# Will this change to a Trainium2 kernel pass its check?

The kernel runs 3 model parts in a row (fastc, vitl, phimoe) on the 8 cores of one Trainium2 chip. It is written with Tile and Bass and kept as a source tree under src/, which a build step joins into one file. The check builds it, runs it in the instruction-level simulator with the race detector on, and compares the outputs with a reference. The source before the change passes.

## The change

~~~diff
--- a/src/common/arena.py
+++ b/src/common/arena.py
@@ -1,7 +1,7 @@
 from src.common.base import F32, P
 KB = 1024
 SLOTS, SLOT_BYTES = 14, 8 * KB
-PLAN = (("const", 13 * KB), ("rows", 11 * KB), ("ring", SLOTS * SLOT_BYTES), ("keep", 14 * KB), ("left", 19 * KB), ("right", 22 * KB))
+PLAN = (("const", 12 * KB), ("rows", 11 * KB), ("ring", SLOTS * SLOT_BYTES), ("keep", 14 * KB), ("left", 19 * KB), ("right", 23 * KB))
 BANK = 2 * KB
 SIZE = {"dt.bfloat16": 2, "dt.float32": 4}
 class Zone:
--- a/src/common/exchange.py
+++ b/src/common/exchange.py
@@ -1,16 +1,22 @@
 from src.common.base import CORES
 GROUP = [list(range(CORES))]
-def scatter(kit, *sets):
-    return _run(kit, sets, "rearrange")
-def gather(kit, *sets):
-    return _run(kit, sets, "repeat")
-def _run(kit, sets, form):
-    tc, waits = kit.tc, []
-    with tc.collective(replica_groups=GROUP, sems=len(sets), shared_outs=[move[0] for moves in sets for move in moves]) as cc:
-        for sem, moves in zip(cc.sems, sets):
-            total = 0
-            for dst, dst_dims, src, src_dims in moves:
-                total += cc.remote_dma_broadcast_einops(dst, src, remote_sem=sem, sizes={"R": CORES, "S": CORES}, **{form: f"R {src_dims} -> S {dst_dims}"})
-            waits.append(cc.wait_inc(sem, total, acquire=[move[0] for move in moves]))
-    return waits
+class Opened:
+    def __init__(self, kit, buffers, sets=1, **options):
+        self.context = kit.tc.collective(replica_groups=GROUP, sems=sets, shared_outs=buffers, **options)
+        self.cc = self.context.__enter__()
+    def close(self):
+        self.context.__exit__(None, None, None)
+def scatter(kit, *sets, opened=None):
+    _run(kit, sets, "rearrange", opened)
+def gather(kit, *sets, opened=None):
+    _run(kit, sets, "repeat", opened)
+def _run(kit, sets, form, opened):
+    opened = opened or Opened(kit, [move[0] for moves in sets for move in moves], len(sets))
+    cc = opened.cc
+    for sem, moves in zip(cc.sems, sets):
+        total = 0
+        for dst, dst_dims, src, src_dims in moves:
+            total += cc.remote_dma_broadcast_einops(dst, src, remote_sem=sem, sizes={"R": CORES, "S": CORES}, **{form: f"R {src_dims} -> S {dst_dims}"})
+        cc.wait_inc(sem, total, acquire=[move[0] for move in moves])
+    opened.close()
 
--- a/src/common/rank0.py
+++ b/src/common/rank0.py
@@ -1,28 +1,30 @@
 from concourse.libnrt import ArmIdentity
 from concourse.replica_groups import get_cc_xor_peer_info
 from src.common.base import CORES, POOL
-from src.common.exchange import GROUP
+from src.common.exchange import Opened
 ARMS = 128
 def route(logical):
     return get_cc_xor_peer_info(logical, logical % CORES)
-def collect(kit, *sets, then=None, engines=(POOL,), stream=None):
-    tc = kit.tc
-    wholes = [whole for moves in sets for _, whole, _ in moves]
-    with tc.collective(replica_groups=GROUP, sems=len(sets), shared_outs=wholes, alternate_barrier_sems=True, stream=stream) as cc:
-        for arm in tc.SwitchCoreId(list(engines), n=ARMS):
-            rank = arm.logical % CORES
-            if not rank:
-                cc.wait_entry_barrier(synchronizes=[])
-            for sem, moves in zip(cc.sems, sets):
-                if rank:
-                    way = route(arm.logical)
-                    for place, _, part in moves:
-                        cc.remote_dma(place(rank), part, remote_sem=sem, pid=way.peer_pid, routing_id=way.peer_routing_id, dma_engine_mask=way.peer_dma_mask)
-                else:
-                    chip = [ArmIdentity(k, n=ARMS).logical for k in range(ARMS)]
-                    mates = [core for core in chip if core // CORES == arm.logical // CORES and core % CORES]
-                    count = len(moves) * sum(route(core).peer_dma_mask.bit_count() for core in mates)
-                    cc.wait_inc(sem, count, acquire=[whole for _, whole, _ in moves])
-            if then and not rank:
-                then()
+def meet(kit, wholes, sets=1, stream=None):
+    return Opened(kit, wholes, sets, alternate_barrier_sems=True, stream=stream)
+def collect(kit, *sets, then=None, engines=(POOL,), stream=None, opened=None):
+    opened = opened or meet(kit, [whole for moves in sets for _, whole, _ in moves], len(sets), stream)
+    cc = opened.cc
+    for arm in kit.tc.SwitchCoreId(list(engines), n=ARMS):
+        rank = arm.logical % CORES
+        if not rank:
+            cc.wait_entry_barrier(synchronizes=[])
+        for sem, moves in zip(cc.sems, sets):
+            if rank:
+                way = route(arm.logical)
+                for place, _, part in moves:
+                    cc.remote_dma(place(rank), part, remote_sem=sem, pid=way.peer_pid, routing_id=way.peer_routing_id, dma_engine_mask=way.peer_dma_mask)
+            else:
+                chip = [ArmIdentity(k, n=ARMS).logical for k in range(ARMS)]
+                mates = [core for core in chip if core // CORES == arm.logical // CORES and core % CORES]
+                count = len(moves) * sum(route(core).peer_dma_mask.bit_count() for core in mates)
+                cc.wait_inc(sem, count, acquire=[whole for _, whole, _ in moves])
+        if then and not rank:
+            then()
+    opened.close()
 
--- a/src/phimoe/finish.py
+++ b/src/phimoe/finish.py
@@ -6,8 +6,8 @@
 class Finish:
     def __init__(self, kit, env, big, zone):
         self.kit, self.env, self.big, self.zone = kit, env, big, zone
-        self.every = big.tile("p_every_o", [P, 8, C.KC * N], BF, at=4096)
     def clear(self):
+        self.every = self.big.tile("p_every_o", [P, 8, C.KC * N], BF, at=4096)
         self.kit.nc.gpsimd.memset(self.every[:], 0.0)
     def product(self, mixed, tiles):
         kit, nc, stream = self.kit, self.kit.nc, self.env.stream
--- a/src/phimoe/last.py
+++ b/src/phimoe/last.py
@@ -1,5 +1,5 @@
 from src.common.base import BF, F32, P, Act, Alu
-from src.common.exchange import gather
+from src.common.exchange import Opened, gather
 from src.phimoe import config as C
 from src.vitl.config import SLOPE
 UP, DOWN, TOTAL = 2, 3, 2
@@ -7,12 +7,15 @@
 class Last:
     def __init__(self, kit, env, vit, big, small):
         self.kit, self.env, self.vit, self.big, self.small = kit, env, vit, big, small
+        self.every = big.tile("l_every", [P, 8, KC, C.B], BF, at=0)
+        self.opened = Opened(kit, [self.every[:]])
     def send(self, h, x):
         kit, nc = self.kit, self.kit.nc
         mine = self.small.tile("l_mine", [P, KC, C.B], BF)
         nc.vector.tensor_copy(mine[:], h[:, :, P - C.B :])
-        self.every = self.big.tile("l_every", [P, 8, KC, C.B], BF, at=0)
-        gather(kit, [(self.every[:], "p R k c", mine[:], "p k c")])
+        gather(kit, [(self.every[:], "p R k c", mine[:], "p k c")], opened=self.opened)
+        self.parts = self.big.tile("l_parts", [P, 8, KC * C.B], BF, at=4096)
+        self.opened = Opened(kit, [self.parts[:]])
         self.x = self.small.tile("l_x", [P, KC * P], BF)
         nc.scalar.activation(out=self.x[:], in_=x[:], func=Act.Copy, scale=SLOPE)
     def up(self):
@@ -38,8 +41,7 @@
                 nc.tensor.matmul(out[:, c, :], lhsT=w, rhs=self.hid[:, k, :], start=False, stop=k == 3)
         part = self.small.tile("l_part", [P, KC * C.B], BF)
         nc.vector.tensor_scalar(out=part[:], in0=out[:].rearrange("p k c -> p (k c)"), scalar1=1.0 / SLOPE, scalar2=None, op0=Alu.mult)
-        self.parts = self.big.tile("l_parts", [P, 8, KC * C.B], BF, at=0)
-        gather(kit, [(self.parts[:], "p R c", part[:], "p c")])
+        gather(kit, [(self.parts[:], "p R c", part[:], "p c")], opened=self.opened)
         env.stream.arrival(self.parts, self.parts[0:1, 0, 0:1])
     def total(self):
         kit, nc = self.kit, self.kit.nc
--- a/src/phimoe/layer.py
+++ b/src/phimoe/layer.py
@@ -48,19 +48,20 @@
     env.stream.done("kpast")
 def beside_mlp(kit, env, vit, x):
     arena = kit.arena
-    low, big, small = arena.right.part(0, 10 * 1024), arena.right.part(14 * 1024, 8 * 1024), arena.keep.part(0, 8 * 1024)
+    low, big, small = arena.right.part(0, 10 * 1024), arena.right.part(14400, 8 * 1024), arena.keep.part(0, 8 * 1024)
     late = arena.right.part(10 * 1024, 4 * 1024)
     keys, env.y1 = env.keys, low.tile("l_y1", [P, 8, C.B], BF)
     last, norm, qkv = Last(kit, env, vit, big, small), Norm(kit, env, small), Qkv(kit, env, small)
     attn, end = Attention(kit, env, late, small), Finish(kit, env, big, small)
     return {
         0: [lambda: last.send(vit.h, x)],
-        2: [attn.clear, end.clear],
+        2: [attn.clear],
         8: [last.up],
         10: [last.down],
         15: [last.total],
         16: [norm.center],
         17: [norm.scale],
+        18: [end.clear],
         19: [norm.apply],
         20: [lambda: qkv.project(norm.h, range(0, 3))],
         21: [lambda: qkv.project(norm.h, range(3, 5)), lambda: qkv.value(norm.h)],
--- a/src/vitl/layer.py
+++ b/src/vitl/layer.py
@@ -1,6 +1,6 @@
 from src.common.base import BF, POOL, SP, P, Act, Env
 from src.common.consts import load_bias, load_column, load_row
-from src.common.rank0 import collect
+from src.common.rank0 import collect, meet
 from src.common.warm import load_table, spread_row
 from src.vitl import config as C
 from src.vitl.attn import attention
@@ -29,14 +29,20 @@
         spread_row(kit, env.b_down[:], env.row_down, 6, "b_down")
         meanwhile()
     x = attention(kit, env, y0, arena.left.restart(), keep, at_exchange)
+    steps = beside(x)
     start(kit, env, x, arena.left.restart())
-    steps = beside(x)
     full = arena.ring.tile("y1_full", [P, 8, C.D], BF, at=8 * 1024)
-    mlp(kit, env, arena.left, arena.keep, steps, lambda y1, half: publish_y1(kit, full, y1, half))
-def publish_y1(kit, full, y1, half):
-    nc, cols = kit.nc, slice(half * 512, (half + 1) * 512)
-    rows = kit.outs[1][:, :].rearrange("(r p) c -> p r c", p=P)
-    nc.sync.dma_start(out=rows[:, 0, cols], in_=y1[:, cols])
-    store = lambda: nc.sync.dma_start(out=rows[:, 1:8, cols], in_=full[:, 1:8, cols])
-    collect(kit, [(lambda r: full[:, r, cols], full[:, :, cols], y1[:, cols])], then=store, engines=(POOL, SP), stream=f"y1{half}")
+    mlp(kit, env, arena.left, arena.keep, steps, Publisher(kit, full))
+class Publisher:
+    def __init__(self, kit, full):
+        self.kit, self.full = kit, full
+    def meet(self, half):
+        cols = slice(half * 512, (half + 1) * 512)
+        self.opened = meet(self.kit, [self.full[:, :, cols]], stream=f"y1{half}")
+    def send(self, y1, half):
+        kit, nc, full, cols = self.kit, self.kit.nc, self.full, slice(half * 512, (half + 1) * 512)
+        rows = kit.outs[1][:, :].rearrange("(r p) c -> p r c", p=P)
+        nc.sync.dma_start(out=rows[:, 0, cols], in_=y1[:, cols])
+        store = lambda: nc.sync.dma_start(out=rows[:, 1:8, cols], in_=full[:, 1:8, cols])
+        collect(kit, [(lambda r: full[:, r, cols], full[:, :, cols], y1[:, cols])], then=store, engines=(POOL, SP), opened=self.opened)
 
--- a/src/vitl/mlp.py
+++ b/src/vitl/mlp.py
@@ -13,7 +13,7 @@
     nc.gpsimd.tensor_scalar(out=env.bias[:], in0=twice[:, bass.ds(kit.pid * 4, 32)], scalar1=C.SLOPE, scalar2=None, op0=Alu.mult)
     env.xb = zone.tile("vm_xb", [P, C.D], F32)
     nc.vector.tensor_tensor(out=env.xb[:], in0=x[:], in1=env.b_down[:], op=Alu.add)
-def mlp(kit, env, zone, keep, beside, half_done):
+def mlp(kit, env, zone, keep, beside, publisher):
     nc, stream, arena = kit.nc, env.stream, kit.arena
     y1 = keep.tile("y1", [P, C.D], BF, at=12 * 1024)
     hid = zone.tile("vm_hid", [P, 32, P], BF)
@@ -24,7 +24,7 @@
     def finish(half):
         part = slice(half * 512, (half + 1) * 512)
         nc.vector.scalar_tensor_tensor(out=y1[:, part], in0=ys[half][:], scalar=1.0 / C.SLOPE, in1=env.xb[:, part], op0=Alu.mult, op1=Alu.add)
-        half_done(y1, half)
+        publisher.send(y1, half)
     with kit.tc.manual_schedule(engines={kit.PE}):
         for m in range(32 + LAG):
             if m < 32:
@@ -33,6 +33,8 @@
                 for c in range(C.KC):
                     nc.tensor.matmul(pre[:], lhsT=up[:, c, (m % 4) * P : (m % 4 + 1) * P], rhs=env.h[:, c, :], start=c == 0, stop=c == C.KC - 1)
                 nc.scalar.activation(out=hid[:, m, :], in_=pre[:], func=Act.Silu, scale=C.SLOPE, bias=env.bias[:, m : m + 1])
+            if m == 31:
+                publisher.meet(0)
             if m >= LAG:
                 down(m - LAG, 0)
                 if m - LAG < 8:
@@ -49,6 +51,7 @@
         stream.done("vu7")
         stream.refill()
         finish(0)
+        publisher.meet(1)
         for m in range(8, 32):
             down(m, 1)
             for step in beside.get(25 + m, ()):
~~~

## Review

The diff moves the l_every allocation of Last into its __init__ in src/phimoe/last.py and beside(x) ahead of start in src/vitl/layer.py, and shifts big to offset 14400 of the right region. Which tiles do beside_mlp and the functions near it place, at which offsets, and in which step does each run?

~~~text
$ cat -n src/phimoe/layer.py | sed -n '1,80p'
1	from src.common.base import BF, F32, P, Alu, Env
2	from src.common.consts import load_row, signed_swap
3	from src.phimoe import config as C
4	from src.phimoe.attn import Attention
5	from src.phimoe.finish import Finish
6	from src.phimoe.last import Last
7	from src.phimoe.norm import Norm
8	from src.phimoe.qkv import Qkv
9	from src.phimoe.weights import columns
10	from src.vitl.config import SLOPE
11	from concourse import bass
12	def prepare(kit, stream, const, temp):
13	    nc, ident = kit.nc, kit.ident
14	    env = Env()
15	    env.stream = stream
16	    env.cols = columns(kit).load(const, temp, 6, nc.gpsimd)
17	    env.swap = signed_swap(kit, const, 64, "swap64")
18	    own = temp.tile("p_own32", [64, C.MINE], F32)
19	    nc.vector.reduce_sum(out=own[:], in_=ident[0:64, 0:64].rearrange("p (b g) -> p b g", g=C.G), axis=kit.X)
20	    env.own = const.tile("p_own", [64, C.MINE], BF)
21	    nc.vector.tensor_copy(env.own[:], own[:])
22	    env.mean, env.ones32 = const.tile("p_mean", [P, P], BF), const.tile("p_ones32", [C.B, P], F32)
23	    nc.gpsimd.memset(env.mean[:], 1.0 / 1024)
24	    nc.gpsimd.memset(env.ones32[:], 1.0)
25	    env.ident32 = const.tile("p_ident32", [C.B, C.B], F32)
26	    nc.gpsimd.tensor_copy(env.ident32[:], ident[0 : C.B, 0 : C.B])
27	    flags, flag = temp.tile("p_flags", [P, 8], F32), const.tile("p_flag", [P, 1], F32)
28	    nc.gpsimd.memset(flags[:], 0.0)
29	    nc.gpsimd.memset(flags[:, 7:8], 1.0)
30	    nc.gpsimd.tensor_copy(flag[:], flags[:, bass.ds(kit.pid, 1)])
31	    env.only7, env.flag_row = const.tile("p_only7", [P, C.B], BF), const.tile("p_flag_row", [1, C.B], BF)
32	    nc.gpsimd.tensor_scalar(out=env.only7[:], in0=ident[:, P - C.B :], scalar1=flag[:], scalar2=None, op0=Alu.mult)
33	    nc.gpsimd.tensor_scalar(out=env.flag_row[:], in0=kit.ones[0:1, 0 : C.B], scalar1=flag[0:1, :], scalar2=None, op0=Alu.mult)
34	    row = load_row(kit, temp, "p_row_down", kit.ins["vitl_b_down"], nc.gpsimd)
35	    env.row17 = const.tile("p_row17", [1, 1024], BF)
36	    nc.gpsimd.tensor_scalar(out=env.row17[:], in0=row[:], scalar1=SLOPE, scalar2=None, op0=Alu.mult)
37	    return env
38	def turn_keys(kit, env):
39	    nc = kit.nc
40	    env.keys = kit.arena.rows.restart().tile("p_keys", [P, C.MINE, C.S + 1], BF)
41	    past = env.stream.get("kpast")[:].rearrange("p (n e) -> p n e", e=P)
42	    for i in range(C.MINE // 2):
43	        out = kit.arena.bank(f"kt{i}", [P, 2, C.S], F32, (2, 3, 4, 5, 0, 1)[i % 6])
44	        for k in range(2):
45	            for s in range(2):
46	                nc.tensor.matmul(out[:, k, s * P : (s + 1) * P], lhsT=past[:, 4 * i + 2 * k + s, :], rhs=kit.ident[:], start=True, stop=True)
47	        nc.vector.tensor_copy(env.keys[:, 2 * i : 2 * i + 2, 0 : C.S], out[:])
48	    env.stream.done("kpast")
49	def beside_mlp(kit, env, vit, x):
50	    arena = kit.arena
51	    low, big, small = arena.right.part(0, 10 * 1024), arena.right.part(14 * 1024, 8 * 1024), arena.keep.part(0, 8 * 1024)
52	    late = arena.right.part(10 * 1024, 4 * 1024)
53	    keys, env.y1 = env.keys, low.tile("l_y1", [P, 8, C.B], BF)
54	    last, norm, qkv = Last(kit, env, vit, big, small), Norm(kit, env, small), Qkv(kit, env, small)
55	    attn, end = Attention(kit, env, late, small), Finish(kit, env, big, small)
56	    return {
57	        0: [lambda: last.send(vit.h, x)],
58	        2: [attn.clear, end.clear],
59	        8: [last.up],
60	        10: [last.down],
61	        15: [last.total],
62	        16: [norm.center],
63	        17: [norm.scale],
64	        19: [norm.apply],
65	        20: [lambda: qkv.project(norm.h, range(0, 3))],
66	        21: [lambda: qkv.project(norm.h, range(3, 5)), lambda: qkv.value(norm.h)],
67	        22: [lambda: qkv.rotate(keys, attn.diagonal())],
68	        23: [lambda: attn.scores(keys)],
69	        26: [attn.turn],
70	        27: [lambda: attn.mix(qkv.v)],
71	        29: [lambda: end.product(attn.mixed, range(0, 8))],
72	        30: [lambda: end.product(attn.mixed, range(8, 16)), end.send],
73	        64: [end.total],
74	    }
~~~

The lines show low at 0 to 10240, late at 10240 to 14336 and big from 14*1024 of the right region, with end.clear moved by the diff from step 2 to 18. From the PLAN hunk: how does src/common/arena.py place zones, and what guards a full const zone of 12 KB or a tile placed at a given offset?

~~~text
$ cat -n src/common/arena.py | sed -n '1,65p'
1	from src.common.base import F32, P
2	KB = 1024
3	SLOTS, SLOT_BYTES = 14, 8 * KB
4	PLAN = (("const", 13 * KB), ("rows", 11 * KB), ("ring", SLOTS * SLOT_BYTES), ("keep", 14 * KB), ("left", 19 * KB), ("right", 22 * KB))
5	BANK = 2 * KB
6	SIZE = {"dt.bfloat16": 2, "dt.float32": 4}
7	class Zone:
8	    def __init__(self, pool, name, start, size):
9	        self.pool, self.name, self.start, self.size, self.used, self.most = pool, name, start, size, 0, 0
10	    def tile(self, name, shape, dtype, at=None):
11	        width = SIZE[str(dtype)]
12	        for n in shape[1:]:
13	            width *= n
14	        at = self.used if at is None else at
15	        end = at + (width + 31) // 32 * 32
16	        assert end <= self.size, f"zone {self.name}: {name} ends at {end} of {self.size}"
17	        self.used = max(self.used, end)
18	        self.most = max(self.most, self.used)
19	        return self.pool.tile(list(shape), dtype, name=name, offset=self.start + at)
20	    def restart(self, at=0):
21	        self.used = at
22	        return self
23	    def part(self, start, size):
24	        assert start + size <= self.size
25	        return Zone(self.pool, f"{self.name}+{start}", self.start + start, size)
26	class Arena:
27	    def __init__(self, sbuf, psum):
28	        self.psum, self.zones, at = psum, {}, 0
29	        for name, size in PLAN:
30	            self.zones[name] = Zone(sbuf, name, at, size)
31	            at += size
32	    def __getattr__(self, name):
33	        return self.zones[name]
34	    def bank(self, name, shape, dtype, bank):
35	        return self.psum.tile(list(shape), dtype, name=name, offset=bank * BANK)
36	    def banks(self, name, shape, dtype, numbers):
37	        return [self.bank(f"{name}{i}", shape, dtype, n) for i, n in enumerate(numbers)]
~~~

The layer lines show that the steps reach send, up, down and total of Last. From the diff of src/phimoe/last.py: which bytes of big do l_every and l_parts take, who reads l_every, and does any other tile of Last lie in big?

~~~text
$ cat -n src/phimoe/last.py | sed -n '1,62p'
1	from src.common.base import BF, F32, P, Act, Alu
2	from src.common.exchange import gather
3	from src.phimoe import config as C
4	from src.vitl.config import SLOPE
5	UP, DOWN, TOTAL = 2, 3, 2
6	KC = 8
7	class Last:
8	    def __init__(self, kit, env, vit, big, small):
9	        self.kit, self.env, self.vit, self.big, self.small = kit, env, vit, big, small
10	    def send(self, h, x):
11	        kit, nc = self.kit, self.kit.nc
12	        mine = self.small.tile("l_mine", [P, KC, C.B], BF)
13	        nc.vector.tensor_copy(mine[:], h[:, :, P - C.B :])
14	        self.every = self.big.tile("l_every", [P, 8, KC, C.B], BF, at=0)
15	        gather(kit, [(self.every[:], "p R k c", mine[:], "p k c")])
16	        self.x = self.small.tile("l_x", [P, KC * P], BF)
17	        nc.scalar.activation(out=self.x[:], in_=x[:], func=Act.Copy, scale=SLOPE)
18	    def up(self):
19	        kit, nc = self.kit, self.kit.nc
20	        w = self.env.stream.get("vu0")[:].rearrange("p (k n) -> p k n", k=8)
21	        pre = kit.arena.bank("l_pre", [P, 4, C.B], F32, UP)
22	        for m in range(4):
23	            for c in range(KC):
24	                nc.tensor.matmul(pre[:, m, :], lhsT=w[:, c, m * P : (m + 1) * P], rhs=self.every[:, 7, c, :], start=c == 0, stop=c == KC - 1)
25	        self.hid = self.small.tile("l_hid", [P, 4, C.B], BF)
26	        for m in range(4):
27	            nc.scalar.activation(out=self.hid[:, m, :], in_=pre[:, m, :], func=Act.Silu, scale=SLOPE, bias=self.vit.bias[:, m : m + 1])
28	    def down(self):
29	        kit, nc, env = self.kit, self.kit.nc, self.env
30	        halves = [env.stream.get(key)[:].rearrange("p (k n) -> p k n", k=8) for key in ("vl0", "vr0")]
31	        out = kit.arena.bank("l_down", [P, KC, C.B], F32, DOWN)
32	        for c in range(KC):
33	            cols = slice(c * P, (c + 1) * P)
34	            nc.tensor.matmul(out[:, c, :], lhsT=self.x[:, cols], rhs=env.only7[:], start=True, stop=False)
35	            nc.tensor.matmul(out[:, c, :], lhsT=env.row17[:, cols], rhs=env.flag_row[:], start=False, stop=False)
36	            for k in range(4):
37	                w = halves[c // 4][:, k, c % 4 * P : (c % 4 + 1) * P]
38	                nc.tensor.matmul(out[:, c, :], lhsT=w, rhs=self.hid[:, k, :], start=False, stop=k == 3)
39	        part = self.small.tile("l_part", [P, KC * C.B], BF)
40	        nc.vector.tensor_scalar(out=part[:], in0=out[:].rearrange("p k c -> p (k c)"), scalar1=1.0 / SLOPE, scalar2=None, op0=Alu.mult)
41	        self.parts = self.big.tile("l_parts", [P, 8, KC * C.B], BF, at=0)
42	        gather(kit, [(self.parts[:], "p R c", part[:], "p c")])
43	        env.stream.arrival(self.parts, self.parts[0:1, 0, 0:1])
44	    def total(self):
45	        kit, nc = self.kit, self.kit.nc
46	        out = kit.arena.bank("l_total", [P, KC, C.B], F32, TOTAL)
47	        for r in range(8):
48	            nc.tensor.matmul(out[:], lhsT=kit.ident[:], rhs=self.parts[:, r, :], start=r == 0, stop=r == 7)
49	        nc.vector.tensor_copy(self.env.y1[:], out[:])
~~~

The arena lines show parts placed at start plus offset, with only the end asserted; l_every goes to 0 of big and l_parts moves from 0 to 4096. From the diff of src/phimoe/finish.py: how large is p_every_o, what does its exchange use, and how does it follow l_parts?

~~~text
$ cat -n src/phimoe/finish.py | sed -n '1,60p'
1	from src.common.base import BF, F32, P
2	from src.common.rank0 import collect
3	from src.phimoe import config as C
4	OUT, SUM, Y = 2, 3, (2, 7, 4, 5)
5	N = C.MINE
6	class Finish:
7	    def __init__(self, kit, env, big, zone):
8	        self.kit, self.env, self.big, self.zone = kit, env, big, zone
9	        self.every = big.tile("p_every_o", [P, 8, C.KC * N], BF, at=4096)
10	    def clear(self):
11	        self.kit.nc.gpsimd.memset(self.every[:], 0.0)
12	    def product(self, mixed, tiles):
13	        kit, nc, stream = self.kit, self.kit.nc, self.env.stream
14	        if 0 in tiles:
15	            self.out = kit.arena.bank("p_o", [P, C.KC, N], F32, OUT)
16	        wo = [stream.get(f"po{i}")[:].rearrange("p (k n) -> p k n", k=2) for i in range(2)]
17	        heads = mixed[:].rearrange("p (b g) -> p g b", g=C.G)
18	        for t in tiles:
19	            for g in range(C.G):
20	                nc.tensor.matmul(self.out[:, t, :], lhsT=wo[g // 2][:, g % 2, t * P : (t + 1) * P], rhs=heads[:, g, :], start=g == 0, stop=g == C.G - 1)
21	    def send(self):
22	        kit, nc = self.kit, self.kit.nc
23	        self.env.stream.done("po0", "po1")
24	        self.part = self.zone.restart().tile("p_part_o", [P, C.KC * N], BF)
25	        nc.vector.tensor_copy(self.part[:], self.out[:].rearrange("p t b -> p (t b)"))
26	        collect(kit, [(lambda r: self.every[:, r, :], self.every[:], self.part[:])], stream="y2")
27	    def total(self):
28	        kit, nc, env = self.kit, self.kit.nc, self.env
29	        both = kit.arena.bank("p_sum", [P, 2, C.KC, N], F32, SUM)
30	        for s in range(2):
31	            for h in range(4):
32	                nc.tensor.matmul(both[:, s, :, :], lhsT=kit.ident[:], rhs=self.every[:, 2 * h + s, :] if h or s else self.part[:], start=h == 0, stop=h == 3)
33	        y = self.zone.tile("p_ysum", [P, C.KC, C.B], BF)
34	        nc.vector.tensor_copy(y[:].rearrange("p t (s b) -> p s t b", s=2), both[:])
35	        y2 = self.big.tile("p_y2", [C.B, C.D], BF, at=0)
36	        for n in range(4):
37	            out = kit.arena.bank(f"p_y{n}", [C.B, 512], F32, Y[n])
38	            for k in range(4):
39	                t, cols = 4 * n + k, slice(k * P, (k + 1) * P)
40	                nc.tensor.matmul(out[:, cols], lhsT=y[:, t, :], rhs=kit.ident[:], start=True, stop=False)
41	                nc.tensor.matmul(out[:, cols], lhsT=env.y1[:, t % 8, :], rhs=kit.ident[:], start=False, stop=True)
42	            copy = nc.scalar.copy if n % 2 else nc.vector.tensor_copy
43	            copy(y2[:, n * 512 : (n + 1) * 512], out[:])
44	        nc.sync.dma_start(out=kit.outs[2][:, :], in_=y2[:])
~~~

The Last lines give tile shapes in C.B and KC. From the arena hunk: which lines across src take the right, left, const or rows zones, open collectives, or set the sizes C.B and N, so that offsets and neighbours can be worked out?

~~~text
$ grep -rnE 'arena\.(right|const|rows|keep|left)|^B\b|^B,|^[A-Z, ]*\bB\b.* = |^N = |^N,|scatter\(|gather\(|collect\(|tc\.collective|mlp\(|priority|manual_schedule|tile_pool|Env\(\)' src
src/vitl/layer.py:12:    env = Env()
src/vitl/layer.py:21:    keep = arena.right.restart()
src/vitl/layer.py:22:    qkv(kit, env, y0, arena.left.restart(), keep, rest)
src/vitl/layer.py:28:        env.b_down = arena.rows.tile("v_b_down", [P, C.D], BF, at=8704)
src/vitl/layer.py:31:    x = attention(kit, env, y0, arena.left.restart(), keep, at_exchange)
src/vitl/layer.py:32:    start(kit, env, x, arena.left.restart())
src/vitl/layer.py:35:    mlp(kit, env, arena.left, arena.keep, steps, lambda y1, half: publish_y1(kit, full, y1, half))
src/vitl/layer.py:41:    collect(kit, [(lambda r: full[:, r, cols], full[:, :, cols], y1[:, cols])], then=store, engines=(POOL, SP), stream=f"y1{half}")
src/vitl/mlp.py:16:def mlp(kit, env, zone, keep, beside, half_done):
src/vitl/mlp.py:28:    with kit.tc.manual_schedule(engines={kit.PE}):
src/vitl/attn.py:23:    scatter(kit, [(mine[:], "p R c", mixed[:], "p S c")])
src/vitl/qkv.py:39:    scatter(kit, [(env.q[:], "p R c", sends["q"][:], "p S c"), (env.k[:], "p R c", sends["k"][:], "p S c")])
src/vitl/qkv.py:49:    scatter(kit, [(env.v[:, :, 2 : 2 + 2 * C.E], "p R c", send[:], "p S c")])
src/schedule.py:17:    with tc.sbuf_pool(name="sbuf", bufs=1) as sbuf, tc.psum_pool(name="psum", bufs=1) as psum, tc.manual_schedule(engines={PE, POOL, DVE, ACT}):
src/schedule.py:22:        env = fastc.begin(kit, stream, arena.const, arena.right, arena.keep)
src/schedule.py:26:            others.append(vitl.prepare(kit, stream, arena.const, arena.right))
src/schedule.py:27:            others.append(phimoe.prepare(kit, stream, arena.const, arena.right))
src/schedule.py:30:        vitl.run(kit, vit, y0, rest, publish, lambda: phimoe.turn_keys(kit, phi), lambda x: phimoe.beside_mlp(kit, phi, vit, x))
src/common/rank0.py:8:def collect(kit, *sets, then=None, engines=(POOL,), stream=None):
src/common/rank0.py:11:    with tc.collective(replica_groups=GROUP, sems=len(sets), shared_outs=wholes, alternate_barrier_sems=True, stream=stream) as cc:
src/common/consts.py:6:    nc, zone = kit.nc, kit.arena.const
src/common/exchange.py:3:def scatter(kit, *sets):
src/common/exchange.py:5:def gather(kit, *sets):
src/common/exchange.py:9:    with tc.collective(replica_groups=GROUP, sems=len(sets), shared_outs=[move[0] for moves in sets for move in moves]) as cc:
src/phimoe/config.py:1:B, D, E, S, G = 32, 2048, 128, 256, 4
src/phimoe/layer.py:14:    env = Env()
src/phimoe/layer.py:40:    env.keys = kit.arena.rows.restart().tile("p_keys", [P, C.MINE, C.S + 1], BF)
src/phimoe/layer.py:49:def beside_mlp(kit, env, vit, x):
src/phimoe/layer.py:51:    low, big, small = arena.right.part(0, 10 * 1024), arena.right.part(14 * 1024, 8 * 1024), arena.keep.part(0, 8 * 1024)
src/phimoe/layer.py:52:    late = arena.right.part(10 * 1024, 4 * 1024)
src/phimoe/last.py:15:        gather(kit, [(self.every[:], "p R k c", mine[:], "p k c")])
src/phimoe/last.py:42:        gather(kit, [(self.parts[:], "p R c", part[:], "p c")])
src/phimoe/finish.py:5:N = C.MINE
src/phimoe/finish.py:26:        collect(kit, [(lambda r: self.every[:, r, :], self.every[:], self.part[:])], stream="y2")
src/phimoe/qkv.py:4:N = C.MINE
src/fastc/layer.py:17:    env = Env()
src/fastc/layer.py:21:    env.rows = {"f1": load_bias(kit, kit.arena.rows, "row_f1", kit.ins["fastc_b_f1down"], kit.nc.scalar)}
src/fastc/layer.py:31:    env.row_qk = zero_rows(kit, kit.arena.rows, "row_qk", 2 * C.D)
src/fastc/layer.py:38:        env.rows[key] = load_bias(kit, kit.arena.rows, "row_" + key, ins["fastc_" + name], nc.gpsimd)
src/fastc/layer.py:42:    env.half_bias = kit.arena.const.tile("half_bias", [P, C.KC], F32)
(57 lines in all)
~~~

The layer lines show the right zone parts; the vitl hunk moves beside(x) ahead of start. From that hunk: what does the attention of src/vitl/attn.py place in the right and keep zones, and when are those tiles read last relative to the new buffers of Last?

~~~text
$ cat -n src/vitl/attn.py | sed -n '1,75p'
1	from src.common.attend import Shape, attend
2	from src.common.base import BF, F32, P, Alu
3	from src.common.exchange import scatter
4	from src.common.project import down
5	from src.common.warm import warm
6	from src.vitl import config as C
7	OUT = (0, 1)
8	ORDER = [("fill", 0), ("neg", 0), ("pv", 0), ("fill", 1), ("put", 0), ("back", 0), ("put", 1)]
9	def attention(kit, env, y0, zone, keep, meanwhile):
10	    nc, q, k, v = kit.nc, env.q, env.k, env.v
11	    part = lambda h: slice(C.E * h, C.E * h + C.E)
12	    mixed = keep.tile("v_mixed", [P, 8, P], BF)
13	    halves = lambda lo, hi: [[(0, lo, hi), (1, lo, hi)]]
14	    shape = Shape(
15	        name="va", heads=[0, C.E], q_tiles=8, k_tiles=8, scale=0.125, order=ORDER, early=[], warm=0, filler=0,
16	        fills=halves(0, 512) + halves(512, 1024), stacks=[[(0, range(4)), (1, range(4))], [(0, range(4, 8)), (1, range(4, 8))]],
17	        q=lambda h, j: q[part(h), j, :], raw=lambda h, j: q[part(h), j, :], keys=lambda h: k[part(h)].rearrange("p r c -> p (r c)"), k=lambda h, i: k[part(h), i, :],
18	        value=lambda h, i: v[:, i, 1 + 65 * h : 66 + 65 * h], row=None,
19	        values=lambda out: out[:, 1:129].rearrange("p (h e) -> p h e", h=2), sums=lambda out: out[:, 0:130:129], tiles=[q, k, v, mixed, env.bv],
20	    )
21	    attend(kit, shape, zone, lambda j: mixed[:, j, :], env.bv[:])
22	    mine = keep.tile("v_mine", [P, 8, P], BF)
23	    scatter(kit, [(mine[:], "p R c", mixed[:], "p S c")])
24	    warm(kit, 3, 7, "vo")
25	    meanwhile()
26	    env.stream.arrival(mine, mine[0:1, 0, 0:1])
27	    env.stream.refill()
28	    x = keep.tile("v_x1", [P, C.D], F32)
29	    for s in range(2):
30	        w = env.stream.get(f"vo{s}")[:].rearrange("p (k n) -> p k n", k=8)
31	        y = kit.arena.bank(f"vo_y{s}", [P, 512], F32, OUT[s])
32	        down(kit, [[(y[:], None)]], lambda c, _: mine[:, c, :], lambda c: w[:, c, :], 8, env.row_o[:, s * 512 : (s + 1) * 512])
33	        nc.vector.tensor_tensor(out=x[:, s * 512 : (s + 1) * 512], in0=y[:], in1=y0[:], op=Alu.add)
34	    env.stream.done("vo0", "vo1")
35	    env.stream.refill()
36	    return x
~~~

The attention lines show v_mixed, v_mine and the F32 v_x1 taken from keep, which src/vitl/layer.py:21 sets to the restarted right zone; C.B is 32, so l_every fills 4096 bytes. From that keep: which tiles does src/vitl/qkv.py place before them, and so where does v_x1 end against 14400?

~~~text
$ cat -n src/vitl/qkv.py | sed -n '1,56p'
1	from src.common.base import BF, F32, P, Act, Alu
2	from src.common.exchange import scatter
3	from src.common.norm import affine, normalize
4	from src.common.warm import warm
5	from src.vitl import config as C
6	NORM, QK, V = 0, (1, 2, 3, 4), (5, 6)
7	SLOT = 2 * C.E + 4
8	def hidden(kit, env, y0, zone):
9	    nc, cols = kit.nc, env.cols
10	    z = zone.tile("v_z", [P, 512], BF)
11	    normalize(kit, zone, y0[:], z[:], C.EPS, "vn")
12	    warm(kit, 8, 5, "vn")
13	    turned = kit.arena.bank("v_zt", [P, C.HALF, P], F32, NORM)
14	    for c in range(C.HALF):
15	        nc.tensor.matmul(turned[:, c, :], lhsT=z[:, c * P : (c + 1) * P], rhs=kit.ident[:], start=True, stop=True)
16	    h = zone.tile("v_h", [P, C.KC, P], BF)
17	    for c in range(C.KC):
18	        affine(kit, nc.scalar if c < C.HALF else nc.vector, h[:, c, :], turned[:, c % C.HALF, :], cols("g_a", c), cols("b_a", c))
19	    return h
20	def qkv(kit, env, y0, zone, keep, between):
21	    nc, cols, stream, arena = kit.nc, env.cols, env.stream, kit.arena
22	    env.q, env.k, env.v = keep.tile("vq", [P, 8, P], BF), keep.tile("vk", [P, 8, P], BF), keep.tile("vv", [P, 8, SLOT], BF)
23	    nc.gpsimd.memset(env.v[:], 1.0)
24	    h = hidden(kit, env, y0, zone)
25	    sends, i = {}, 0
26	    for n in "qk":
27	        sends[n] = zone.tile("s_" + n, [P, 8, P], BF)
28	        for m in range(8):
29	            w = stream.get(f"v{n}{m // 4}")[:].rearrange("p (k n) -> p k n", k=8)
30	            out = arena.bank(f"{n}ps{m}", [P, P], F32, QK[i % 4])
31	            i += 1
32	            for c in range(C.KC):
33	                nc.tensor.matmul(out[:], lhsT=w[:, c, (m % 4) * P : (m % 4 + 1) * P], rhs=h[:, c, :], start=c == 0, stop=c == C.KC - 1)
34	            if m % 2:
35	                nc.vector.tensor_scalar(out=sends[n][:, m, :], in0=out[:], scalar1=cols("b_" + n, m), scalar2=None, op0=Alu.add)
36	            else:
37	                nc.scalar.activation(out=sends[n][:, m, :], in_=out[:], func=Act.Identity, bias=cols("b_" + n, m))
38	        stream.done(f"v{n}0", f"v{n}1")
39	    scatter(kit, [(env.q[:], "p R c", sends["q"][:], "p S c"), (env.k[:], "p R c", sends["k"][:], "p S c")])
40	    between()
41	    send = zone.tile("s_v", [P, 8, P], BF)
42	    for s in range(2):
43	        w = stream.get(f"vv{s}")[:].rearrange("p (k n) -> p k n", k=8)
44	        out = arena.bank(f"vps{s}", [P, 512], F32, V[s])
45	        for c in range(C.KC):
46	            nc.tensor.matmul(out[:], lhsT=h[:, c, :], rhs=w[:, c, :], start=c == 0, stop=c == C.KC - 1)
47	        nc.scalar.copy(out=send[:, 4 * s : 4 * s + 4, :], in_=out[:].rearrange("p (a b) -> p a b", b=P))
48	    stream.done("vv0", "vv1")
49	    scatter(kit, [(env.v[:, :, 2 : 2 + 2 * C.E], "p R c", send[:], "p S c")])
~~~

The grep showed mlp and Env users and the exchanges. From the diff of src/vitl/mlp.py: what does start place and read, where on PE and Pool do the steps run relative to meet(0), finish(0) and meet(1), and is x still read after the new buffers?

~~~text
$ cat -n src/vitl/mlp.py | sed -n '1,66p'
1	from concourse import bass
2	from src.common.base import BF, F32, P, Act, Alu
3	from src.common.norm import normed
4	from src.vitl import config as C
5	NORM, PRE, OUT = (2, 3), (4, 5, 6), (0, 1)
6	ALL = slice(0, P)
7	LAG = 2
8	def start(kit, env, x, zone):
9	    nc, cols = kit.nc, env.cols
10	    env.h = normed(kit, zone, NORM, [lambda: x[:]], [[(ALL, ALL, ALL)]], P, C.KC, lambda c: cols("g_m", c), lambda c: cols("b_m", c), C.EPS, "vm", idle=((12, 7),))
11	    env.bias = zone.tile("vm_bias", [P, 32], F32)
12	    twice = cols.tile[:, cols.at["b_up"] : cols.at["b_up"] + 64]
13	    nc.gpsimd.tensor_scalar(out=env.bias[:], in0=twice[:, bass.ds(kit.pid * 4, 32)], scalar1=C.SLOPE, scalar2=None, op0=Alu.mult)
14	    env.xb = zone.tile("vm_xb", [P, C.D], F32)
15	    nc.vector.tensor_tensor(out=env.xb[:], in0=x[:], in1=env.b_down[:], op=Alu.add)
16	def mlp(kit, env, zone, keep, beside, half_done):
17	    nc, stream, arena = kit.nc, env.stream, kit.arena
18	    y1 = keep.tile("y1", [P, C.D], BF, at=12 * 1024)
19	    hid = zone.tile("vm_hid", [P, 32, P], BF)
20	    ys = [arena.bank(f"vm_y{s}", [P, 512], F32, OUT[s]) for s in range(2)]
21	    def down(m, half):
22	        w = stream.get(f"v{'lr'[half]}{m // 8 * 2}")[:].rearrange("p (k n) -> p k n", k=8)
23	        nc.tensor.matmul(ys[half][:], lhsT=hid[:, m, :], rhs=w[:, m % 8, :], start=m == 0, stop=m == 31)
24	    def finish(half):
25	        part = slice(half * 512, (half + 1) * 512)
26	        nc.vector.scalar_tensor_tensor(out=y1[:, part], in0=ys[half][:], scalar=1.0 / C.SLOPE, in1=env.xb[:, part], op0=Alu.mult, op1=Alu.add)
27	        half_done(y1, half)
28	    with kit.tc.manual_schedule(engines={kit.PE}):
29	        for m in range(32 + LAG):
30	            if m < 32:
31	                up = stream.get(f"vu{m // 4}")[:].rearrange("p (k n) -> p k n", k=8)
32	                pre = arena.bank(f"vm_pre{m}", [P, P], F32, PRE[m % 3])
33	                for c in range(C.KC):
34	                    nc.tensor.matmul(pre[:], lhsT=up[:, c, (m % 4) * P : (m % 4 + 1) * P], rhs=env.h[:, c, :], start=c == 0, stop=c == C.KC - 1)
35	                nc.scalar.activation(out=hid[:, m, :], in_=pre[:], func=Act.Silu, scale=C.SLOPE, bias=env.bias[:, m : m + 1])
36	            if m >= LAG:
37	                down(m - LAG, 0)
38	                if m - LAG < 8:
39	                    down(m - LAG, 1)
40	            for step in beside.get(m, ()) if m < 32 else ():
41	                step()
42	            if m % 4 == 3 and m >= 7:
43	                stream.done(f"vu{(m - 4) // 4}")
44	            if m >= LAG and (m - LAG) % 8 == 7:
45	                stream.done(f"vl{(m - LAG) // 8 * 2}")
46	            if m == 11:
47	                stream.done("vr0")
48	            stream.refill()
49	        stream.done("vu7")
50	        stream.refill()
51	        finish(0)
52	        for m in range(8, 32):
53	            down(m, 1)
54	            for step in beside.get(25 + m, ()):
55	                step()
56	        finish(1)
57	        for step in beside[64]:
58	            step()
~~~

The arena lines assert the end of a tile and of a part against the zone, and the diff cuts const to 12 KB. From const in the PLAN: which lines over src place tiles, in const and in the zones of phimoe, and what sizes do they ask for?

~~~text
$ grep -rnE '(const|zone|temp|late|small|low|rows|keep)\.(restart\(.*\)\.)?tile\(' src
src/vitl/layer.py:28:        env.b_down = arena.rows.tile("v_b_down", [P, C.D], BF, at=8704)
src/vitl/mlp.py:11:    env.bias = zone.tile("vm_bias", [P, 32], F32)
src/vitl/mlp.py:14:    env.xb = zone.tile("vm_xb", [P, C.D], F32)
src/vitl/mlp.py:18:    y1 = keep.tile("y1", [P, C.D], BF, at=12 * 1024)
src/vitl/mlp.py:19:    hid = zone.tile("vm_hid", [P, 32, P], BF)
src/vitl/attn.py:12:    mixed = keep.tile("v_mixed", [P, 8, P], BF)
src/vitl/attn.py:22:    mine = keep.tile("v_mine", [P, 8, P], BF)
src/vitl/attn.py:28:    x = keep.tile("v_x1", [P, C.D], F32)
src/vitl/qkv.py:10:    z = zone.tile("v_z", [P, 512], BF)
src/vitl/qkv.py:16:    h = zone.tile("v_h", [P, C.KC, P], BF)
src/vitl/qkv.py:22:    env.q, env.k, env.v = keep.tile("vq", [P, 8, P], BF), keep.tile("vk", [P, 8, P], BF), keep.tile("vv", [P, 8, SLOT], BF)
src/vitl/qkv.py:27:        sends[n] = zone.tile("s_" + n, [P, 8, P], BF)
src/vitl/qkv.py:41:    send = zone.tile("s_v", [P, 8, P], BF)
src/common/norm.py:9:    stats = zone.tile(name + "_st", [n, parts * 6], F32)
src/common/norm.py:12:    mv = zone.tile(name + "_mv", [n, 2], F32)
src/common/norm.py:14:    rs = zone.tile(name + "_rs", [n, 1], F32)
src/common/norm.py:18:        shift = zone.tile(name + "_nm", [n, 1], F32)
src/common/norm.py:33:    h = zone.tile(name + "_h", [128, chunks, width], BF)
src/common/norm.py:42:        z = zone.tile(f"{name}_z{t}", [x.shape[0], chunks * 128], BF)
src/common/consts.py:7:    kit.ident = zone.tile("ident", [P, P], BF)
src/common/consts.py:9:    kit.ones = zone.tile("ones", [P, 512], BF)
src/common/consts.py:11:    kit.first = zone.tile("first", [P, P], BF)
src/common/consts.py:15:    kit.scratch = zone.tile("scratch", [1, 1], F32)
src/common/consts.py:17:    kit.power = zone.tile("power", [P, 1], F32)
src/common/consts.py:21:    out = zone.tile(name, [P, P], BF)
src/common/consts.py:28:    t = zone.tile(name, [P, n], BF)
src/common/consts.py:36:    t = zone.tile(name, [1, math.prod(vector.shape)], BF)
src/common/consts.py:40:    t = zone.tile(name, [math.prod(vector.shape), 1], BF)
src/common/consts.py:55:        self.raw = temp.tile(self.name + "_raw", [self.n, P], BF)
src/common/consts.py:56:        self.tile, self.bank = zone.tile(self.name, [P, self.n], F32), bank
src/common/attend.py:18:    top = [zone.tile(f"{n}_top{i}", [P, fills], F32) for i in range(3)]
src/common/attend.py:19:    negm = [zone.tile(f"{n}_negm{i}", [P, heads], BF) for i in range(3)]
src/common/attend.py:20:    shift = [zone.tile(f"{n}_shift{i}", [P, P], BF) for i in range(2)] if heads == 2 else []
src/common/attend.py:21:    prob = [zone.tile(f"{n}_prob{i}", [P, heads * s.k_tiles, P], BF) for i in range(3)]
src/common/attend.py:22:    inv = [zone.tile(f"{n}_inv{i}", [P, heads], F32) for i in range(2)]
src/common/attend.py:23:    mix = [zone.tile(f"{n}_mix{i}", [P, heads * E], BF) for i in range(2)]
src/phimoe/norm.py:14:        self.c = zone.tile("n_c", [P, KC, C.B], BF)
src/phimoe/norm.py:16:        self.sq = zone.tile("n_sq", [P, KC, C.B], BF)
src/phimoe/norm.py:23:        v, rs = zone.tile("n_v", [C.B, 1], F32), zone.tile("n_rs", [C.B, 1], F32)
src/phimoe/norm.py:26:        self.diag = zone.tile("n_diag", [C.B, C.B], F32)
(93 lines in all)
~~~

The vitl lines put vq, vk, vv, v_mixed, v_mine and v_x1 at 2048+2048+2112+2048+2048+4096 = 14400, so big from 14400 clears v_x1 if E is 64. From y1_full in the ring at 8 KB in the diff: where are ring slots and the vu, vl, vr weights assigned, and what fills const?

~~~text
$ grep -rnE 'SLOTS|SLOT_BYTES|def (done|refill|get|arrival|columns)|"(vu|vl|vr)|f"v(u|l|r|\{)|\.most|const\.tile\(|\(kit, const|ring\.|full =|^E\b|^B, |E, |\.load\(' src
src/vitl/layer.py:14:    env.cols = columns(kit).load(const, temp, 7, nc.gpsimd)
src/vitl/layer.py:15:    env.row_o = load_bias(kit, const, "v_row_o", ins["vitl_b_o"], nc.gpsimd)
src/vitl/layer.py:16:    env.row_down = load_row(kit, const, "v_row_down", ins["vitl_b_down"], nc.gpsimd)
src/vitl/layer.py:17:    env.bv = load_column(kit, const, "v_bv", ins["vitl_b_v"], nc.gpsimd)
src/vitl/layer.py:34:    full = arena.ring.tile("y1_full", [P, 8, C.D], BF, at=8 * 1024)
src/vitl/mlp.py:5:NORM, PRE, OUT = (2, 3), (4, 5, 6), (0, 1)
src/vitl/mlp.py:13:    nc.gpsimd.tensor_scalar(out=env.bias[:], in0=twice[:, bass.ds(kit.pid * 4, 32)], scalar1=C.SLOPE, scalar2=None, op0=Alu.mult)
src/vitl/mlp.py:22:        w = stream.get(f"v{'lr'[half]}{m // 8 * 2}")[:].rearrange("p (k n) -> p k n", k=8)
src/vitl/mlp.py:26:        nc.vector.scalar_tensor_tensor(out=y1[:, part], in0=ys[half][:], scalar=1.0 / C.SLOPE, in1=env.xb[:, part], op0=Alu.mult, op1=Alu.add)
src/vitl/mlp.py:31:                up = stream.get(f"vu{m // 4}")[:].rearrange("p (k n) -> p k n", k=8)
src/vitl/mlp.py:35:                nc.scalar.activation(out=hid[:, m, :], in_=pre[:], func=Act.Silu, scale=C.SLOPE, bias=env.bias[:, m : m + 1])
src/vitl/mlp.py:43:                stream.done(f"vu{(m - 4) // 4}")
src/vitl/mlp.py:45:                stream.done(f"vl{(m - LAG) // 8 * 2}")
src/vitl/mlp.py:47:                stream.done("vr0")
src/vitl/mlp.py:49:        stream.done("vu7")
src/vitl/weights.py:10:        out += [Load(f"v{n}{s}", (0, (8, 512), w[:, :, s * 512 : (s + 1) * 512])) for s in range(2)]
src/vitl/weights.py:14:        mlp[f"vu{s}"] = Load(f"vu{s}", (0, (8, 512), up[:, :, bass.ds(block * 512, 512)]))
src/vitl/weights.py:19:            mlp[f"v{half}{s}"] = Load(f"v{half}{s}", *pieces)
src/vitl/weights.py:21:def columns(kit):
src/vitl/qkv.py:29:            w = stream.get(f"v{n}{m // 4}")[:].rearrange("p (k n) -> p k n", k=8)
src/vitl/qkv.py:38:        stream.done(f"v{n}0", f"v{n}1")
src/schedule.py:2:from src.common.base import ACT, DVE, PE, POOL, Kit
src/schedule.py:17:    with tc.sbuf_pool(name="sbuf", bufs=1) as sbuf, tc.psum_pool(name="psum", bufs=1) as psum, tc.manual_schedule(engines={PE, POOL, DVE, ACT}):
src/schedule.py:31:        print("SBUF bytes", {z.name: (z.most, z.size) for z in arena.zones.values()}, sum(n for _, n in PLAN))
src/common/base.py:8:PE, ACT, DVE, POOL, SP = EngineType.PE, EngineType.Activation, EngineType.DVE, EngineType.Pool, EngineType.SP
src/common/arena.py:3:SLOTS, SLOT_BYTES = 14, 8 * KB
src/common/arena.py:4:PLAN = (("const", 13 * KB), ("rows", 11 * KB), ("ring", SLOTS * SLOT_BYTES), ("keep", 14 * KB), ("left", 19 * KB), ("right", 22 * KB))
src/common/arena.py:9:        self.pool, self.name, self.start, self.size, self.used, self.most = pool, name, start, size, 0, 0
src/common/arena.py:18:        self.most = max(self.most, self.used)
src/common/flow.py:20:    def done(self, last, tiles):
src/common/stream.py:1:from src.common.arena import SLOTS
src/common/stream.py:14:    def arrival(self, tile, ap):
src/common/stream.py:16:    def refill(self, upto=None):
src/common/stream.py:17:        limit = min(len(self.loads), self.released + SLOTS, upto or len(self.loads))
src/common/stream.py:22:        tile = kit.arena.ring.tile(f"w{self.next}", [P, SLOT], BF, at=self.next % SLOTS * 2 * SLOT)
src/common/stream.py:43:    def get(self, key):
src/common/stream.py:45:    def done(self, *keys):
src/common/consts.py:61:        groups.load(engine, moves, [self.raw])
src/common/attend.py:3:E = 64
src/common/attend.py:52:                        inst = nc.tensor.matmul(turned[base : base + E, 0:P], lhsT=negm[j % 3][:, h : h + 1].to_broadcast([P, E]), rhs=kit.ident[:], start=True, stop=True)
(86 lines in all)
~~~

The grep showed w tiles at next % SLOTS * 2 * SLOT (src/common/stream.py:22) and y1_full at 8 KB, yet not which weight lies there. From that line: in which order do all loads enter the stream, so that the last tenants of y1_full's bytes can be set against publisher.meet(0) at m == 31?

~~~text
$ grep -rnE 'Load\(|loads|mlp\[|return.*mlp|for (s|n|key|i|half) in .*(s|\)|")\:$|weights\(|Stream\(|^SLOT|out \+=|out = \[' src
src/vitl/attn.py:29:    for s in range(2):
src/vitl/weights.py:6:def loads(kit):
src/vitl/weights.py:8:    for n in ("q", "k", "v", "o"):
src/vitl/weights.py:10:        out += [Load(f"v{n}{s}", (0, (8, 512), w[:, :, s * 512 : (s + 1) * 512])) for s in range(2)]
src/vitl/weights.py:12:    for s in range(8):
src/vitl/weights.py:14:        mlp[f"vu{s}"] = Load(f"vu{s}", (0, (8, 512), up[:, :, bass.ds(block * 512, 512)]))
src/vitl/weights.py:15:    for s in range(0, 8, 2):
src/vitl/weights.py:16:        for half in "lr":
src/vitl/weights.py:19:            mlp[f"v{half}{s}"] = Load(f"v{half}{s}", *pieces)
src/vitl/weights.py:20:    return out, mlp
src/vitl/qkv.py:7:SLOT = 2 * C.E + 4
src/vitl/qkv.py:26:    for n in "qk":
src/vitl/qkv.py:42:    for s in range(2):
src/schedule.py:6:from src.fastc.weights import loads as fastc_loads
src/schedule.py:8:from src.phimoe.weights import loads as phimoe_loads
src/schedule.py:10:from src.vitl.weights import loads as vitl_loads
src/schedule.py:12:def all_loads(kit):
src/schedule.py:13:    head, loads = vitl_loads(kit)
src/schedule.py:14:    loads |= phimoe_loads(kit)
src/schedule.py:15:    return fastc_loads(kit.ins) + head + [loads[key] for key in TAIL.split()]
src/schedule.py:20:        stream = Stream(kit, all_loads(kit))
src/common/norm.py:36:            for i in range(2):
src/common/arena.py:3:SLOTS, SLOT_BYTES = 14, 8 * KB
src/common/stream.py:3:SLOT = 4096
src/common/stream.py:9:    def __init__(self, kit, loads):
src/common/stream.py:10:        self.kit, self.loads = kit, loads
src/common/stream.py:17:        limit = min(len(self.loads), self.released + SLOTS, upto or len(self.loads))
src/common/stream.py:21:        kit, load = self.kit, self.loads[self.next]
src/common/stream.py:47:        while self.released < len(self.loads) and self.loads[self.released].key in self.finished:
src/common/attend.py:69:            for i in range(max(len(keys) for _, keys in group)):
src/common/attend.py:80:                for i in range(s.k_tiles):
src/phimoe/norm.py:37:        for half in range(2):
src/phimoe/layer.py:42:    for i in range(C.MINE // 2):
src/phimoe/layer.py:45:            for s in range(2):
src/phimoe/attn.py:34:        for s in range(2):
src/phimoe/attn.py:48:            for s in range(2):
src/phimoe/finish.py:30:        for s in range(2):
src/phimoe/finish.py:36:        for n in range(4):
src/phimoe/weights.py:5:def loads(kit):
src/phimoe/weights.py:9:    out = [
(62 lines in all)
~~~

The grep showed that src/schedule.py:13-15 joins the fastc loads, the eight head loads and the keys of TAIL, but not the order inside TAIL nor the fastc count. From that: which pair of neighbouring keys can lie under y1_full, and how are the stages and engines scheduled around it?

~~~text
$ cat -n src/schedule.py | sed -n '1,33p'
1	from src.common.arena import PLAN, Arena
2	from src.common.base import ACT, DVE, PE, POOL, Kit
3	from src.common.consts import constants
4	from src.common.stream import Stream
5	from src.fastc import layer as fastc
6	from src.fastc.weights import loads as fastc_loads
7	from src.phimoe import layer as phimoe
8	from src.phimoe.weights import loads as phimoe_loads
9	from src.vitl import layer as vitl
10	from src.vitl.weights import loads as vitl_loads
11	TAIL = "kpast vu0 vu1 vl0 vr0 vu2 vu3 vl2 pq0 pq1 pkv vu4 vl4 vu5 vpast vu6 po0 vu7 vl6 po1 vr2 vr4 vr6"
12	def all_loads(kit):
13	    head, loads = vitl_loads(kit)
14	    loads |= phimoe_loads(kit)
15	    return fastc_loads(kit.ins) + head + [loads[key] for key in TAIL.split()]
16	def run(tc, ins, outs):
17	    with tc.sbuf_pool(name="sbuf", bufs=1) as sbuf, tc.psum_pool(name="psum", bufs=1) as psum, tc.manual_schedule(engines={PE, POOL, DVE, ACT}):
18	        arena = Arena(sbuf, psum)
19	        kit = Kit(tc, ins, outs, arena)
20	        stream = Stream(kit, all_loads(kit))
21	        constants(kit)
22	        env = fastc.begin(kit, stream, arena.const, arena.right, arena.keep)
23	        stream.refill(upto=10)
24	        others = []
25	        def prepare():
26	            others.append(vitl.prepare(kit, stream, arena.const, arena.right))
27	            others.append(phimoe.prepare(kit, stream, arena.const, arena.right))
28	        y0, rest, publish = fastc.run(kit, env, prepare, lambda: [other.cols.turn() for other in others])
29	        vit, phi = others
30	        vitl.run(kit, vit, y0, rest, publish, lambda: phimoe.turn_keys(kit, phi), lambda x: phimoe.beside_mlp(kit, phi, vit, x))
31	        print("SBUF bytes", {z.name: (z.most, z.size) for z in arena.zones.values()}, sum(n for _, n in PLAN))
~~~

TAIL is printed: 23 keys, with pq1, pkv, vu4 and on behind pq0 and vr6 last. The fastc count was not shown, so the exact tenants of y1_full stay open, as do the barrier code and the const sum. Does the check of the changed kernel agree that the byte ranges and earlier openings hold?

## Verdict

1. The change moves big to 14400 of right, shrinks const, and opens l_every, l_parts and the y1 exchanges before their transfers.
2. l_every is now open while start still reads v_x1 (mlp.py:10, 15). right holds vq 2048, vk 2048, vv 8*132*2 = 2112 (with E 64), v_mixed 2048, v_mine 2048, v_x1 4096: end 14400. The old 14336 would overlap by 64 bytes; 14400 does not. big ends at 22592 of 23552. Closed, given E.
3. l_parts (4096 to 8192) opens in step 0 beside l_every (0 to 4096), which up reads in step 8. Disjoint, closed. p_every_o shares l_parts' bytes, but is now placed and cleared in step 18, after total read l_parts in step 15.
4. meet(0) at m == 31 claims bytes of ring slots 1 and 2 before vu7 is released and before down reads vl6 at m 32 and 33. TAIL ends in vr6. If vr6 lies in slot 0, slots 1 and 2 last hold pq1 and pkv, whose steps end at 21. Likely, but the fastc count was not read: open, and the risk that weighs most.
5. Exchange order stays l_every, l_parts, y2, y10, y11; no step key lies between meet(0) and finish(0), or from 33 to 56. No new crossing is seen; the library's barrier code was not read.
6. const at 12 KB and fastc's possible use of the dropped return of scatter or gather are open, likely harmless. The kernel likely passes.

Forecast: passes.

## The check

~~~text
tile_stack_fastc_vitl_phimoe.py: 38 modules, 1542 lines
Relative error of output 0 in the simulator: 3.740e-03
Relative error of output 1 in the simulator: 4.559e-03
Relative error of output 2 in the simulator: 5.979e-03
1 passed
~~~

## What the pass rests on

The check passes, so the byte ranges and early openings held, though the pass shows no cause. Safety likely rests on big starting at 14400, where v_x1 ends. From tc.collective in the diff: what does lib/concourse/tile.py say about tiles placed at an offset over a live tile, and about shared_outs at entry?

~~~text
$ grep -rnE 'shared_outs|offset.*overlap|overlap.*(tile|slot)|waiting for tile slot|def collective|use.after|released.*(tile|read)' lib/concourse/tile.py
(library or docs, not printed)
~~~

The passing check leaves open what Tile does when l_every would overlap a v_x1 that start reads later. From pool.tile with an offset in src/common/arena.py: which pages in docs describe release of tiles, overlap of offsets and the resulting deadlock?

~~~text
$ grep -rnE 'overlap|offset=|released|tile slot' docs
(library or docs, not printed)
~~~

The greps pointed to lines 48 to 65 of docs/trainium-docs/programming-models/02-tile.md on placed tiles and to line 2266 on of lib/concourse/tile.py. From the first: what happens to the older of two overlapping placed tiles when it is read after the newer one was written?

~~~text
$ cat -n docs/trainium-docs/programming-models/02-tile.md | sed -n '46,68p'
(library or docs, not printed)
~~~

The grep also pointed to lines 2329 to 2528 of lib/concourse/tile.py. From shared_outs there: does opening a collective count as a write of these buffers, waiting for readers of the bytes?

~~~text
$ cat -n lib/concourse/tile.py | sed -n '2425,2500p'
(library or docs, not printed)
~~~

Line 48 of 02-tile.md says a placed tile's first write waits for the last use of tiles written earlier on its bytes; lines 2482 to 2492 of tile.py show that opening issues a signal on Pool which, for groups other than HBM pairs, releases the shared buffers, not whether it counts as a write. What happens if end.clear returns to step 2, while l_parts is open?

The changed l_parts and p_every_o share bytes 4096 to 8192 of big. What guards them is the order of steps: end.clear places and clears p_every_o in step 18, after last.total read l_parts in step 15. With the clear in step 2, l_parts is opened but not yet filled; its gather in step 10 stands behind the memset on Pool. The memset would then wait for the last use of l_parts in step 15, which itself needs that gather, so Tile's scheduler should find a cycle.

~~~diff
--- a/src/phimoe/layer.py
+++ b/src/phimoe/layer.py
@@ -55,13 +55,12 @@
     attn, end = Attention(kit, env, late, small), Finish(kit, env, big, small)
     return {
         0: [lambda: last.send(vit.h, x)],
-        2: [attn.clear],
+        2: [attn.clear, end.clear],
         8: [last.up],
         10: [last.down],
         15: [last.total],
         16: [norm.center],
         17: [norm.scale],
-        18: [end.clear],
         19: [norm.apply],
         20: [lambda: qkv.project(norm.h, range(0, 3))],
         21: [lambda: qkv.project(norm.h, range(3, 5)), lambda: qkv.value(norm.h)],
~~~

Deadlock at the build is likely: Tile's scheduler should refuse the kernel, with the memset of p_every_o in src/phimoe/finish.py or the l_parts gather waiting for a tile slot; the 8 cores should never run.

~~~text
tile_stack_fastc_vitl_phimoe.py: 38 modules, 1541 lines
E   concourse.bass_interp.DeadlockException: Deadlock detected!
E   Tile w41_3988 (needed by I-5262, InstRemoteWaitInc from src/common/stream.py:26) is waiting for a slot of tag 'offset=130048 bytes=8192 bufs=1 align_bytes=32' of pool 'sbuf' (bufs=1); all of that tag's slots are held by w27_2397.
E   Tile w42_4118 (needed by I-5267, InstRemoteWaitInc from src/common/stream.py:26) is waiting for a slot of tag 'offset=23552 bytes=8192 bufs=1 align_bytes=32' of pool 'sbuf' (bufs=1); all of that tag's slots are held by w28_2403.
E   Tile p_every_o_3621 (needed by I-3622, InstMemset from src/phimoe/finish.py:11) is waiting for a slot of tag 'offset=190528 bytes=4096 bufs=1 align_bytes=32' of pool 'sbuf' (bufs=1); all of that tag's slots are held by l_parts_3593.
E   If the tiles on a line above must be live at the same time, raise bufs= for their tag or give some of them another tag.
E   If tiles on the same bytes must be live at the same time, give one of them other bytes, for example with offset= or a larger ring window.
Core 0 deadlocked waiting for tile slot w41_3988 (space=SB, bytes=1048576, tag=Some("offset=130048 bytes=8192 bufs=1 align_bytes=32_sbuf_95")) in I-5262
Core 0 deadlocked waiting for tile slot w42_4118 (space=SB, bytes=1048576, tag=Some("offset=23552 bytes=8192 bufs=1 align_bytes=32_sbuf_95")) in I-5267
Core 0 deadlocked waiting for tile slot p_every_o_3621 (space=SB, bytes=524288, tag=Some("offset=190528 bytes=4096 bufs=1 align_bytes=32_sbuf_95")) in I-3622
(cores stuck: [0]; every core's waits and its program are in check.log)
1 failed
~~~

## Why

In the changed kernel, l_parts and p_every_o share bytes 4096 to 8192 of big. Per 02-tile.md, the first write of a tile placed by offset waits for the last use of tiles written earlier on its bytes. Step 18 clears p_every_o after last.total read l_parts in step 15; this passed. With end.clear in step 2, l_parts was already opened in step 0 but gathered only in step 10, and the build was refused: the memset at src/phimoe/finish.py:11 waited for a slot held by l_parts. That run bears out this order alone; big at 14400 and the early publisher.meet calls were not isolated. To carry away: among l_every, l_parts and p_every_o, sharing bytes held where the later tile was first used after the earlier one's last reading step, and failed where p_every_o was cleared between the opening of l_parts and its last read.

Read before the verdict: src/phimoe/layer.py:1-80, src/common/arena.py:1-65, src/phimoe/last.py:1-62, src/phimoe/finish.py:1-60, src/vitl/attn.py:1-75, src/vitl/qkv.py:1-56, src/vitl/mlp.py:1-66, src/schedule.py:1-33.
